# Will this change to a Trainium2 kernel pass its check?

The kernel runs 3 model parts in a row (jina, sd15, granite350) on the 8 cores of one Trainium2 chip. It is written with Tile and Bass and kept as a source tree under src/, which a build step joins into one file. The check builds it, runs it in the instruction-level simulator with the race detector on, and compares the outputs with a reference. The source before the change passes.

## The change

~~~diff
--- a/src/common/arena.py
+++ b/src/common/arena.py
@@ -40,7 +40,11 @@
         names, Space.named = Space.named, set()
         return [t[:] for t in [*self.tensors, self.psum] if t.name in names]
     def banks(self, k):
-        k.tr = Ring(k, "psum", lambda p: [p[:, i, :].bitcast(BF) for i in (0, 1)])
-        k.mm = Ring(k, "psum", lambda p: [p[:, i, :] for i in (2, 3)])
-        k.acc = Ring(k, "psum", lambda p: [p[:, 4:6, :], p[:, 6:8, :]])
+        one = Ring(k, "psum", lambda p: [p[:, i, :] for i in range(4)])
+        two = Ring(k, "psum", lambda p: [p[:, 4:6, :], p[:, 6:8, :]])
+        low, high = one.part(0, 1), one.part(2, 3)
+        self.sets = {"all": (low, high, two), "main": (high, high, two.part(0)), "back": (low, low, two.part(1))}
+        self.use(k, "all")
+    def use(self, k, name):
+        k.tr, k.mm, k.acc = self.sets[name]
 
--- /dev/null
+++ b/src/common/background.py
@@ -0,0 +1,26 @@
+class Background:
+    def __init__(self, k):
+        self.k, self.threads, self.turn = k, [], 0
+    def add(self, *threads):
+        self.threads += threads
+    def fill(self, n=1):
+        k = self.k
+        for _ in range(n):
+            if not self.threads:
+                return
+            i = self.turn % len(self.threads)
+            k.arena.use(k, "back")
+            try:
+                next(self.threads[i])
+                self.turn += 1
+            except StopIteration:
+                self.threads.pop(i)
+            k.arena.use(k, "main")
+    def finish(self):
+        while self.threads:
+            self.fill()
+def run(steps, between=None):
+    for _ in steps:
+        if between:
+            between()
+
--- a/src/common/blocks.py
+++ b/src/common/blocks.py
@@ -16,9 +16,9 @@
     for b, lane in enumerate((k.act, k.dve)):
         slot = k.tr.take(k.pe)
         k.pe.wait(*ready[b])
-        read = k.pe.mark(turn(k, slot.ap, src, range(cut[b], cut[b + 1]), n))
+        read = k.pe.mark(turn(k, slot.bf, src, range(cut[b], cut[b + 1]), n))
         lane.wait(read)
-        tick = copy(k, lane, out(b), slot.ap[:, : n * (cut[b + 1] - cut[b])].rearrange("p (c t) -> p c t", t=n))
+        tick = copy(k, lane, out(b), slot.bf[:, : n * (cut[b + 1] - cut[b])].rearrange("p (c t) -> p c t", t=n))
         slot.free = (tick,)
         moved.append(tick)
     return (read,), moved
--- a/src/common/consts.py
+++ b/src/common/consts.py
@@ -44,8 +44,8 @@
     nc = k.nc
     slot = k.tr.take(k.pe)
     k.pe.wait(*k.flat_in, k.ident_in)
-    k.dve.wait(k.pe.mark(nc.tensor.transpose(slot.ap[:, :128], k.flat, k.ident)))
-    k.cols_in = k.dve.mark(nc.vector.tensor_copy(out=k.cols, in_=slot.ap[:, :128]))
+    k.dve.wait(k.pe.mark(nc.tensor.transpose(slot.bf[:, :128], k.flat, k.ident)))
+    k.cols_in = k.dve.mark(nc.vector.tensor_copy(out=k.cols, in_=slot.bf[:, :128]))
     slot.free = (k.cols_in,)
 def column(k, name, i=0, n=128):
     c = k.col[name] + i
--- a/src/common/order.py
+++ b/src/common/order.py
@@ -1,4 +1,5 @@
-from src.common.base import Space
+from copy import copy
+from src.common.base import BF, Space
 class Lane:
     def __init__(self, k, eng, name):
         self.eng, self.sem, self.n, self.seen = eng, k.tc.alloc_semaphore(f"lane_{name}"), 0, {}
@@ -18,10 +19,17 @@
 class Slot:
     def __init__(self, ap):
         self.ap, self.free = ap, ()
+    @property
+    def bf(self):
+        return self.ap.bitcast(BF)
 class Ring:
     def __init__(self, space, name, cut=None):
         self.tensor = space.tensors[name]
         self.slots, self.at = [Slot(ap) for ap in (cut(self.tensor[:]) if cut else [self.tensor[:]])], -1
+    def part(self, *which):
+        other = copy(self)
+        other.slots, other.at = [self.slots[i] for i in which], -1
+        return other
     def take(self, *lanes):
         Space.named.add(self.tensor.name)
         self.at += 1
--- a/src/granite/attend.py
+++ b/src/granite/attend.py
@@ -23,9 +23,9 @@
     dn = k.dve.mark(nc.vector.tensor_scalar(out=g.gdn[:, t, :], in0=k.ident, scalar1=st.ap[:, 3:4], scalar2=None, op0=ALU.mult))
     tr = k.tr.take(k.pe)
     k.pe.wait(tick)
-    done = k.pe.mark(turn(k, tr.ap, p.ap, range(2), 128))
+    done = k.pe.mark(turn(k, tr.bf, p.ap, range(2), 128))
     k.act.wait(done)
-    tick = copy(k, k.act, g.gpT[:, t], tr.ap[:, 0:256].rearrange("p (s c) -> p s c", s=2))
+    tick = copy(k, k.act, g.gpT[:, t], tr.bf[:, 0:256].rearrange("p (s c) -> p s c", s=2))
     tr.free, st.free, p.free = (tick,), (dn,), (done,)
     return tick, dn
 def mixing(k, ready):
--- a/src/granite/keys.py
+++ b/src/granite/keys.py
@@ -6,9 +6,9 @@
     k.pe.wait(*g.in_["k"], k.ident_in)
     for a in range(4):
         for s in range(2):
-            mm = nc.tensor.transpose(tr.ap[:, 256 * a + 128 * s : 256 * a + 128 * s + 128], g.gkc[:, 4 * i + a, s, :], k.ident)
+            mm = nc.tensor.transpose(tr.bf[:, 256 * a + 128 * s : 256 * a + 128 * s + 128], g.gkc[:, 4 * i + a, s, :], k.ident)
     lane.wait(k.pe.mark(mm), *after)
-    g.keys_in = copy(k, lane, g.gkT[:, 4 * i : 4 * i + 4, 0:S], tr.ap.rearrange("p (a s) -> p a s", a=4))
+    g.keys_in = copy(k, lane, g.gkT[:, 4 * i : 4 * i + 4, 0:S], tr.bf.rearrange("p (a s) -> p a s", a=4))
     tr.free = (g.keys_in,)
 def clear_queries(k, after):
     k.pool.wait(*after)
--- a/src/granite/qkv.py
+++ b/src/granite/qkv.py
@@ -21,8 +21,8 @@
     st.free = (tick,)
     tr = k.tr.take(k.pe)
     k.pe.wait(tick)
-    k.dve.wait(k.pe.mark(turn(k, tr.ap, g.gxn, range(5), N)))
-    tick = copy(k, k.dve, g.gxT, tr.ap[:, : 5 * N].rearrange("p (c t) -> p c t", c=5))
+    k.dve.wait(k.pe.mark(turn(k, tr.bf, g.gxn, range(5), N)))
+    tick = copy(k, k.dve, g.gxT, tr.bf[:, : 5 * N].rearrange("p (c t) -> p c t", c=5))
     tr.free = (tick,)
     mm = k.mm.take(k.pe)
     k.pe.wait(tick, g.gain_in)
@@ -45,15 +45,15 @@
     tr = k.tr.take(k.pe)
     k.pe.wait(done)
     for n in range(5):
-        inst = nc.tensor.transpose(tr.ap[:, N * n : N * n + N], g.gqd[:, n].rearrange("p d e -> p (d e)"), k.ident[:N, :N])
+        inst = nc.tensor.transpose(tr.bf[:, N * n : N * n + N], g.gqd[:, n].rearrange("p d e -> p (d e)"), k.ident[:N, :N])
     done = k.pe.mark(inst)
     g.new_in = []
     for par, lane in enumerate((k.act, k.dve)):
         lo = E * par
         rows = g.gqb[lo : lo + E].rearrange("p t i c -> p (t i c)")
         dst = bass.AP(tensor=rows.tensor, offset=rows.offset + 4 * par, ap=[list(rows.ap[0]), [2048, 2], [136, 16], [1, 4]])
-        src = tr.ap[lo : lo + E, 0:256].rearrange("p (h t i w) -> p t i h w", h=4, t=2, w=2)[:, :, :, :, par]
-        key = tr.ap[lo : lo + E, 256:320].rearrange("p (i w) -> p i w", w=2)[:, :, par : par + 1]
+        src = tr.bf[lo : lo + E, 0:256].rearrange("p (h t i w) -> p t i h w", h=4, t=2, w=2)[:, :, :, :, par]
+        key = tr.bf[lo : lo + E, 256:320].rearrange("p (i w) -> p i w", w=2)[:, :, par : par + 1]
         lane.wait(done, g.clear_in)
         for t in range(2):
             one = bass.AP(tensor=dst.tensor, offset=dst.offset + 2048 * t, ap=[list(dst.ap[0]), [136, 16], [1, 4]])
--- a/src/jina/attend.py
+++ b/src/jina/attend.py
@@ -58,12 +58,12 @@
     nc, j = k.nc, k.j
     ta, tc = k.tr.take(k.pe), k.tr.take(k.pe)
     k.pe.wait(tick)
-    k.act.wait(k.pe.mark(nc.tensor.transpose(ta.ap[:, 0:128], mix.ap[:, 0:128], k.ident)))
-    done = k.pe.mark(nc.tensor.transpose(tc.ap[:64, 0:128], mix.ap[:, 128:192], k.ident))
+    k.act.wait(k.pe.mark(nc.tensor.transpose(ta.bf[:, 0:128], mix.ap[:, 0:128], k.ident)))
+    done = k.pe.mark(nc.tensor.transpose(tc.bf[:64, 0:128], mix.ap[:, 128:192], k.ident))
     mix.free = (done,)
     k.dve.wait(done, k.cols_in)
-    a = k.act.mark(nc.scalar.activation(out=j.jmab[:, t, :], in_=ta.ap[:, 0:128], func=ACTF.Identity, bias=column(k, "jina_b_v", 0)))
-    c = k.dve.mark(nc.vector.tensor_scalar(out=j.jmc[:, t, :], in0=tc.ap[:64, 0:128], scalar1=column(k, "jina_b_v", 1, 64), scalar2=None, op0=ALU.add))
+    a = k.act.mark(nc.scalar.activation(out=j.jmab[:, t, :], in_=ta.bf[:, 0:128], func=ACTF.Identity, bias=column(k, "jina_b_v", 0)))
+    c = k.dve.mark(nc.vector.tensor_scalar(out=j.jmc[:, t, :], in0=tc.bf[:64, 0:128], scalar1=column(k, "jina_b_v", 1, 64), scalar2=None, op0=ALU.add))
     ta.free, tc.free = (a,), (c,)
     return a, c
 def tile(k, t):
--- a/src/jina/qkv.py
+++ b/src/jina/qkv.py
@@ -12,10 +12,10 @@
     j = k.j
     slot = k.tr.take(k.pe)
     k.pe.wait(k.ident_in, j.x_in[t])
-    done = k.pe.mark(turn(k, slot.ap, (j.jx if t < 3 else j.jx_other)[:, t % 3, :], range(KT), 128))
+    done = k.pe.mark(turn(k, slot.bf, (j.jx if t < 3 else j.jx_other)[:, t % 3, :], range(KT), 128))
     lane = k.dve if t % 2 else k.act
     lane.wait(done)
-    j.xT_in[t] = copy(k, lane, j.jxT[:, :, 128 * t : 128 * t + 128], slot.ap[:, : 128 * KT].rearrange("p (c t) -> p c t", c=KT))
+    j.xT_in[t] = copy(k, lane, j.jxT[:, :, 128 * t : 128 * t + 128], slot.bf[:, : 128 * KT].rearrange("p (c t) -> p c t", c=KT))
     slot.free = (j.xT_in[t],)
 def values(k, t):
     j = k.j
--- a/src/sd15/attend.py
+++ b/src/sd15/attend.py
@@ -6,8 +6,8 @@
     s = k.s
     tr = k.tr.take(k.pe)
     k.pe.wait(k.ident_in, s.w_in["mem"])
-    k.act.wait(k.pe.mark(turn(k, tr.ap, s.smem, range(6), 128)))
-    tick = copy(k, k.act, s.smT, tr.ap[:, :C].rearrange("p (c t) -> p c t", c=6))
+    k.act.wait(k.pe.mark(turn(k, tr.bf, s.smem, range(6), 128)))
+    tick = copy(k, k.act, s.smT, tr.bf[:, :C].rearrange("p (c t) -> p c t", c=6))
     tr.free = (tick,)
     mm = k.mm.take(k.pe)
     k.pe.wait(tick, s.w_in["wck"], s.w_in["wcv"])
@@ -62,11 +62,11 @@
     tr, pT = k.tr.take(k.pe), s.pT.take(k.dve)
     k.pe.wait(tick)
     for h in range(HEADS):
-        inst = turn(k, tr.ap[:, n * h :], w[:, h, :], range(nb), 128)
+        inst = turn(k, tr.bf[:, n * h :], w[:, h, :], range(nb), 128)
     done = k.pe.mark(inst)
     p.free = (done,)
     k.dve.wait(done)
-    tick = copy(k, k.dve, pT.ap[:, : HEADS * nb, :], tr.ap[:, : HEADS * n].rearrange("p (b t) -> p b t", t=128))
+    tick = copy(k, k.dve, pT.ap[:, : HEADS * nb, :], tr.bf[:, : HEADS * n].rearrange("p (b t) -> p b t", t=128))
     tr.free = (tick,)
     mm = k.mm.take(k.pe)
     k.pe.wait(tick)
--- a/src/sd15/first.py
+++ b/src/sd15/first.py
@@ -26,8 +26,8 @@
     for t, lane in enumerate((k.act, k.dve)):
         tr = k.tr.take(k.pe)
         k.pe.wait(arrived)
-        lane.wait(k.pe.mark(turn(k, tr.ap, s.sh[:, t, :], range(KT), 128)))
-        tick = copy(k, lane, s.shT[:, :, 128 * t : 128 * t + 128], tr.ap[:, : 128 * KT].rearrange("p (c t) -> p c t", c=KT))
+        lane.wait(k.pe.mark(turn(k, tr.bf, s.sh[:, t, :], range(KT), 128)))
+        tick = copy(k, lane, s.shT[:, :, 128 * t : 128 * t + 128], tr.bf[:, : 128 * KT].rearrange("p (c t) -> p c t", c=KT))
         tr.free = (tick,)
         ticks.append(tick)
     return ticks
~~~

## Review

The diff rewrites Arena.banks so that rings k.tr, k.mm and k.acc are swapped by Arena.use, and adds a Background class that nothing in the diff calls. Which lines of src/ use these rings, Background, fill, arena.use or banks, and which line uses slot.ap from k.tr without the new bf property?

~~~text
$ grep -rnE 'k\.(tr|mm|acc)\b|Background|\.fill\(|arena|banks|background' src
src/schedule.py:3:from src.common.arena import Arena
src/schedule.py:103:        k.arena = Arena(k, stack)
src/schedule.py:105:            k.arena.fill(space, plan)
src/schedule.py:106:        k.arena.banks(k)
src/common/section.py:12:    k.arena.named()
src/common/section.py:17:        done[fin, len(k.lanes)] = k.arena.named()
src/common/arena.py:21:        stack.enter_context(k.nc.sbuf_tensor("arena", [128, SIZE // 4], F32))
src/common/arena.py:23:        self.psum = stack.enter_context(k.nc.psum_tensor("banks", [128, 8, 512], F32))
src/common/arena.py:42:    def banks(self, k):
src/common/arena.py:43:        k.tr = Ring(k, "psum", lambda p: [p[:, i, :].bitcast(BF) for i in (0, 1)])
src/common/arena.py:44:        k.mm = Ring(k, "psum", lambda p: [p[:, i, :] for i in (2, 3)])
src/common/arena.py:45:        k.acc = Ring(k, "psum", lambda p: [p[:, 4:6, :], p[:, 6:8, :]])
src/common/consts.py:45:    slot = k.tr.take(k.pe)
src/common/blocks.py:17:        slot = k.tr.take(k.pe)
src/jina/proj.py:8:    acc = k.acc.take(k.pe)
src/jina/finish.py:8:    acc = k.acc.take(k.pe)
src/jina/ffn.py:9:    mm = k.mm.take(k.pe)
src/jina/ffn.py:24:    acc = k.acc.take(k.pe)
src/jina/attend.py:24:    acc = k.acc.take(k.pe)
src/jina/attend.py:59:    ta, tc = k.tr.take(k.pe), k.tr.take(k.pe)
src/jina/attend.py:74:    out = k.mm.take(k.pe), j.mix.take(k.act)
src/jina/qkv.py:13:    slot = k.tr.take(k.pe)
src/jina/qkv.py:22:    slot = k.mm.take(k.pe)
src/jina/qkv.py:31:        slot = k.mm.take(k.pe)
src/jina/qkv.py:41:        slot = k.mm.take(k.pe)
src/sd15/first.py:27:        tr = k.tr.take(k.pe)
src/sd15/output.py:7:    acc = k.acc.take(k.pe)
src/sd15/ffn.py:7:    mm = k.mm.take(k.pe)
src/sd15/ffn.py:20:    acc = k.acc.take(k.pe)
src/sd15/ffn.py:39:        acc = k.acc.take(k.pe)
src/sd15/attend.py:7:    tr = k.tr.take(k.pe)
src/sd15/attend.py:12:    mm = k.mm.take(k.pe)
src/sd15/attend.py:23:    mm = k.mm.take(k.pe)
src/sd15/attend.py:33:    mm = k.mm.take(k.pe)
src/sd15/attend.py:43:    mm = k.mm.take(k.pe)
src/sd15/attend.py:53:    mm = k.mm.take(k.pe)
src/sd15/attend.py:62:    tr, pT = k.tr.take(k.pe), s.pT.take(k.dve)
src/sd15/attend.py:71:    mm = k.mm.take(k.pe)
src/build.py:3:The modules import each other as usual, by full path: "from src.common.arena import place", "from src.common import arena".
src/granite/ffn.py:9:    acc = k.acc.take(k.pe)
(51 lines in all)
~~~

The grep listed arena.py lines 43-45, schedule.py line 106 and users in every stage, but was cut at 40 of 51 lines, so its list is incomplete; it shows no Background caller. build.py line 3 says modules import by full path. The diff adds "from copy import copy" in order.py, while blocks.py calls a function copy. How does the join treat names of different modules?

~~~text
$ cat -n src/build.py | sed -n '1,80p'
1	"""Joins the modules under src/ into the graded kernel file: python src/build.py [output file].
2	
3	The modules import each other as usual, by full path: "from src.common.arena import place", "from src.common import arena".
4	The walk starts at src/main.py. In the joined file each module's top-level names get the module's path as a prefix, so two
5	modules may use the same name. Not supported: "import *", imports of src modules inside a function, look-ups of a
6	module's names by string (globals(), getattr on a module), assignments to another module's names.
7	"""
8	import ast
9	import json
10	import sys
11	from pathlib import Path
12	
13	SRC = Path(__file__).resolve().parent
14	NAME = (SRC / "NAME").read_text().strip()
15	FUNCS = (ast.FunctionDef, ast.AsyncFunctionDef, ast.Lambda)
16	COMPS = (ast.ListComp, ast.SetComp, ast.DictComp, ast.GeneratorExp)
17	
18	
19	def path_of(module):
20	    return SRC.parent / (module.replace(".", "/") + ".py")
21	
22	
23	def bound(nodes):
24	    """Names that these statements bind in their own scope."""
25	    out, todo = set(), list(nodes)
26	    while todo:
27	        n = todo.pop()
28	        if isinstance(n, (ast.FunctionDef, ast.AsyncFunctionDef, ast.ClassDef)):
29	            out.add(n.name)
30	        elif isinstance(n, (ast.Import, ast.ImportFrom)):
31	            out |= {(a.asname or a.name).split(".")[0] for a in n.names}
32	        elif isinstance(n, COMPS):
33	            todo += [x for x in ast.walk(n) if isinstance(x, ast.NamedExpr)]
34	        elif not isinstance(n, ast.Lambda):
35	            if isinstance(n, ast.Name) and not isinstance(n.ctx, ast.Load):
36	                out.add(n.id)
37	            if isinstance(n, (ast.ExceptHandler, ast.MatchAs, ast.MatchStar)) and n.name:
38	                out.add(n.name)
39	            todo += ast.iter_child_nodes(n)
40	    return out
41	
42	
43	class Module:
44	    def __init__(self, name):
45	        self.name, self.text = name, path_of(name).read_text()
46	        self.tree = ast.parse(self.text, str(path_of(name)))
47	        self.prefix = "" if name == "src.main" else name.removeprefix("src.").replace(".", "_") + "__"
48	        self.names, self.modules, self.drop, self.edits, self.strong, self.futures = {}, {}, [], [], set(), []
49	        for n in ast.walk(self.tree):
50	            ours = isinstance(n, ast.ImportFrom) and (n.level or (n.module or "").split(".")[0] == "src")
51	            ours = ours or isinstance(n, ast.Import) and any(a.name.split(".")[0] == "src" for a in n.names)
52	            if ours and (n not in self.tree.body or getattr(n, "level", 0)):
53	                sys.exit(f"{path_of(name)}:{n.lineno}: import src modules at the top of the file, by full path")
54	            if ours:
55	                self.drop.append(n)
56	                for a in n.names:
57	                    if isinstance(n, ast.Import):
58	                        if not a.asname:
59	                            sys.exit(f"{path_of(name)}:{n.lineno}: write 'import {a.name} as x'")
60	                        self.modules[a.asname] = a.name
61	                    elif path_of(f"{n.module}.{a.name}").exists():
62	                        self.modules[a.asname or a.name] = f"{n.module}.{a.name}"
63	                    else:
64	                        self.names[a.asname or a.name] = (n.module, a.name, n.lineno)
65	            elif isinstance(n, ast.ImportFrom) and n.module == "__future__":
66	                self.drop.append(n)
67	        self.own = bound(n for n in self.tree.body if n not in self.drop)
68	        self.imports = list(dict.fromkeys([m for m, _, _ in self.names.values()] + list(self.modules.values())))
69	
70	    def resolve(self, name, at):
71	        if name in self.own:
72	            return self.name, self.prefix + name
73	        if name not in self.names:
74	            sys.exit(f"{at}: {self.name} has no name {name}")
75	        module, there, line = self.names[name]
76	        return load(module).resolve(there, f"{path_of(self.name)}:{line}")
77	
78	    def edit(self, line, col, old, new):
79	        if new != old:
80	            self.edits.append((line, col, old, new))
~~~

The first grep left open who else defines or imports the name copy, which the diff now also binds in order.py through the standard library. Which lines of src/ define copy, import it or import names from order.py, and does any module take them with a star?

~~~text
$ grep -rnE 'def copy|import .*copy|common.order|import \*|def run|import .*\brun\b|^import' src
src/main.py:1:from src.schedule import run
src/schedule.py:99:def run(tc, ins, outs):
src/common/section.py:3:from src.common.order import Lane
src/common/arena.py:4:from src.common.order import Ring
src/common/consts.py:3:from src.common.order import Ring, split
src/common/blocks.py:10:def copy(k, lane, out, src):
src/jina/plan.py:2:from src.common.order import Ring, split
src/jina/ffn.py:2:from src.common.blocks import copy, product
src/jina/loads.py:1:import numpy as np
src/jina/qkv.py:2:from src.common.blocks import copy, product, turn
src/sd15/first.py:2:from src.common.blocks import copy, turn
src/sd15/output.py:3:from src.common.blocks import copy, product, turned_halves
src/sd15/plan.py:2:from src.common.order import Ring, split
src/sd15/ffn.py:2:from src.common.blocks import copy, product
src/sd15/attend.py:2:from src.common.blocks import copy, product, turn
src/build.py:5:modules may use the same name. Not supported: "import *", imports of src modules inside a function, look-ups of a
src/build.py:8:import ast
src/build.py:9:import json
src/build.py:10:import sys
src/granite/plan.py:2:from src.common.order import Ring, split
src/granite/ffn.py:2:from src.common.blocks import copy, product, turned_halves
src/granite/attend.py:2:from src.common.blocks import copy, turn
src/granite/qkv.py:3:from src.common.blocks import copy, product, turn
src/granite/keys.py:1:from src.common.blocks import copy
~~~

Lines 47, 67 and 72 of build.py showed that order.py's top-level non-src import counts as an own name with the module prefix, and the second list showed one def copy (blocks.py line 10) and no star import in the kernel. Still open: does the rewriting step rename the standard library import in order.py consistently, and also the name inside a method?

~~~text
$ cat -n src/build.py | sed -n '81,160p'
81	
82	    def visit(self, n, scopes, top):
83	        """scopes: the local names of the enclosing functions; top: whether n runs when the module is loaded."""
84	        local = lambda name: any(name in s for s in scopes)
85	        at = f"{path_of(self.name)}:{getattr(n, 'lineno', 0)}"
86	        if isinstance(n, ast.Attribute) and isinstance(n.value, ast.Name) and n.value.id in self.modules and not local(n.value.id):
87	            assert isinstance(n.ctx, ast.Load) and n.lineno == n.end_lineno, f"{at}: not supported"
88	            home, new = load(self.modules[n.value.id]).resolve(n.attr, at)
89	            self.edits.append((n.lineno, n.col_offset, n.end_col_offset, new))
90	            top and self.strong.add(home)
91	            return
92	        if isinstance(n, ast.Name):
93	            if not local(n.id) and (n.id in self.own or n.id in self.names):
94	                home, new = self.resolve(n.id, at)
95	                self.edit(n.lineno, n.col_offset, n.id, new)
96	                top and self.strong.add(home)
97	            return
98	        if isinstance(n, (ast.Import, ast.ImportFrom)):
99	            if not scopes and self.prefix:
100	                for a in n.names:
101	                    short = (a.asname or a.name).split(".")[0]
102	                    if a.asname or "." not in a.name:
103	                        self.edits.append((a.lineno, a.col_offset, a.end_col_offset, f"{a.name} as {self.prefix}{short}"))
104	                    else:
105	                        self.edits.append((a.lineno, a.col_offset, a.end_col_offset, f"{a.name}, {short} as {self.prefix}{short}"))
106	            return
107	        if isinstance(n, ast.Global):
108	            self.edits.append((n.lineno, n.col_offset, n.end_col_offset, "global " + ", ".join(self.prefix + x for x in n.names)))
109	            return
110	        if isinstance(n, (ast.FunctionDef, ast.AsyncFunctionDef, ast.ClassDef)) and not local(n.name) and n.name in self.own:
111	            line = self.text.split("\n")[n.lineno - 1].encode()
112	            self.edit(n.lineno, line.index(n.name.encode(), line.index(b"class " if isinstance(n, ast.ClassDef) else b"def ", n.col_offset) + 4), n.name, self.prefix + n.name)
113	        if isinstance(n, FUNCS):
114	            a = n.args
115	            args = [*a.posonlyargs, *a.args, *a.kwonlyargs, *filter(None, (a.vararg, a.kwarg))]
116	            outer = [*a.defaults, *filter(None, a.kw_defaults), *getattr(n, "decorator_list", ())]
117	            outer += [x for x in (*(y.annotation for y in args), getattr(n, "returns", None)) if x]
118	            for x in outer:
119	                self.visit(x, scopes, top)
120	            body = n.body if isinstance(n.body, list) else [n.body]
121	            mine = bound(body) | {x.arg for x in args}
122	            mine -= {g for x in ast.walk(n) if isinstance(x, ast.Global) for g in x.names}
123	            inner = [s for s in scopes if not isinstance(s, frozenset)] + [mine]
124	            for x in body:
125	                self.visit(x, inner, False)
126	        elif isinstance(n, ast.ClassDef):
127	            for x in (*n.bases, *n.keywords, *n.decorator_list):
128	                self.visit(x, scopes, top)
129	            for x in n.body:
130	                self.visit(x, [*scopes, frozenset(bound(n.body))], top)
131	        elif isinstance(n, COMPS):
132	            self.visit(n.generators[0].iter, scopes, top)
133	            mine = {x.id for g in n.generators for x in ast.walk(g.target) if isinstance(x, ast.Name)}
134	            inner = [s for s in scopes if not isinstance(s, frozenset)] + [mine]
135	            for x in ast.iter_child_nodes(n):
136	                if x is n.generators[0]:
137	                    for y in (x.target, *x.ifs):
138	                        self.visit(y, inner, top)
139	                else:
140	                    self.visit(x, inner, top)
141	        else:
142	            for x in ast.iter_child_nodes(n):
143	                self.visit(x, scopes, top)
144	
145	    def joined(self):
146	        lines = [x.encode() for x in self.text.rstrip("\n").split("\n")]
147	        for line, col, old, new in sorted(set(self.edits), reverse=True):
148	            end = old if isinstance(old, int) else col + len(old.encode())
149	            lines[line - 1] = lines[line - 1][:col] + new.encode() + lines[line - 1][end:]
150	        for n in self.drop:
151	            lines[n.lineno - 1 : n.end_lineno] = [b""] * (n.end_lineno - n.lineno + 1)
152	        return [x.decode() for x in lines]
153	
154	
155	LOADED = {}
156	
157	
158	def load(name):
159	    if name not in LOADED:
160	        if not path_of(name).exists():
~~~

The diff adds Ring.part, which shallow-copies a ring and lists Slot objects, and a bf property on Slot. Which wait does Ring.take insert, when is Slot.free read, and which state of Ring would the copy share or reset?

~~~text
$ cat -n src/common/order.py | sed -n '1,50p'
1	from src.common.base import Space
2	class Lane:
3	    def __init__(self, k, eng, name):
4	        self.eng, self.sem, self.n, self.seen = eng, k.tc.alloc_semaphore(f"lane_{name}"), 0, {}
5	    def mark(self, inst):
6	        inst.then_inc(self.sem, 1)
7	        self.n += 1
8	        return self.sem, self.n
9	    def wait(self, *ticks):
10	        for sem, n in ticks:
11	            if self.seen.get(sem.name, 0) < n:
12	                self.eng.wait_ge(sem, n)
13	                self.seen[sem.name] = n
14	    def then(self, inst):
15	        tick = self.mark(inst)
16	        self.wait(tick)
17	        return tick
18	class Slot:
19	    def __init__(self, ap):
20	        self.ap, self.free = ap, ()
21	class Ring:
22	    def __init__(self, space, name, cut=None):
23	        self.tensor = space.tensors[name]
24	        self.slots, self.at = [Slot(ap) for ap in (cut(self.tensor[:]) if cut else [self.tensor[:]])], -1
25	    def take(self, *lanes):
26	        Space.named.add(self.tensor.name)
27	        self.at += 1
28	        slot = self.slots[self.at % len(self.slots)]
29	        for lane in lanes:
30	            lane.wait(*slot.free)
31	        return slot
32	def split(n):
33	    return lambda ap: [ap[:, i] for i in range(n)]
~~~

The diff edits Arena.banks and keeps Space.named, and the first grep put the psum tensor at arena.py line 23. How does the arena place the tensors, what is the shape and type of the psum tensor given to the rings, and how does named() report what a section used?

~~~text
$ cat -n src/common/arena.py | sed -n '1,46p'
1	from contextlib import ExitStack
2	from concourse import mybir
3	from src.common.base import BF, F32, Space
4	from src.common.order import Ring
5	ZONES = {
6	    "keep": (0, 31488),
7	    "att": (31488, 33792),
8	    "pro": (65280, 16896),
9	    "ffn": (82176, 54528),
10	    "short": (136704, 20736),
11	    "sd": (157440, 55296),
12	    "gcache": (31488, 33792), "gturn": (65280, 16896), "gffn": (82176, 54528),
13	    "sact": (136704, 13824), "sfirst": (150528, 6912), "slate": (150528, 6912),
14	    "gqkv": (157440, 15040), "gact": (172480, 11840),
15	}
16	SIZE = 212736
17	class Arena:
18	    def __init__(self, k, stack: ExitStack):
19	        self.nc, self.tensors = k.nc, []
20	        self.base = -(-k.nc.sbuf_base // 32) * 32
21	        stack.enter_context(k.nc.sbuf_tensor("arena", [128, SIZE // 4], F32))
22	        self.used = {z: 0 for z in ZONES}
23	        self.psum = stack.enter_context(k.nc.psum_tensor("banks", [128, 8, 512], F32))
24	        k.tensors["psum"] = self.psum
25	    def place(self, space, zone, name, shape, dtype):
26	        first, size = ZONES[zone]
27	        at = self.used[zone]
28	        n = mybir.dt.size(dtype)
29	        for d in shape[1:]:
30	            n *= d
31	        self.used[zone] = at + -(-n // 32) * 32
32	        assert self.used[zone] <= size, f"zone {zone} is full at {name}: {self.used[zone]}"
33	        t = self.nc.alloc_sbuf_tensor_at(name, list(shape), dtype, offset=self.base + first + at)
34	        self.tensors.append(t)
35	        space.tensors[name] = t
36	    def fill(self, space, plan):
37	        for zone, name, shape, dtype in plan:
38	            self.place(space, zone, name, shape, dtype)
39	    def named(self):
40	        names, Space.named = Space.named, set()
41	        return [t[:] for t in [*self.tensors, self.psum] if t.name in names]
42	    def banks(self, k):
43	        k.tr = Ring(k, "psum", lambda p: [p[:, i, :].bitcast(BF) for i in (0, 1)])
44	        k.mm = Ring(k, "psum", lambda p: [p[:, i, :] for i in (2, 3)])
45	        k.acc = Ring(k, "psum", lambda p: [p[:, 4:6, :], p[:, 6:8, :]])
~~~

The first grep showed that schedule.py lines 103-106 build the arena and call banks. In which order do the stages run there, and does anything after line 106 switch the rings or start a background thread?

~~~text
$ cat -n src/schedule.py | sed -n '60,130p'
60	    qT = sattend.queries(k, s.swq, (*turned, s.w_in["wq"]))
61	    v = sattend.values(k, (*turned, s.w_in["wv"]))
62	    tick = sattend.attend(k, s.skT, lambda r: s.sv[:, r, :], 256, (kT, qT, v), s.smix)
63	    send(k, port["srm"], HALF, sattend.moves(k, s.smix, s.srm), (tick,))
64	    gloads.later(k, over)
65	    for i in range(4):
66	        keys.turned(k, i, k.dve if i % 2 else k.act, over)
67	    ticks, kept = output.output(k, s.srm, s.swo, "sd15_b_o", s.sx, s.sg_c, s.sb_c,
68	                                (port["srm"].here(), port["sx"].here(), s.w_in["wo"], s.w_in["b_o"]), (s.w_in["g_c"], s.w_in["b_c"]))
69	    gloads.projections(k, last(k))
70	    qT = sattend.queries(k, s.swcq, (*ticks, s.w_in["wcq"]))
71	    tick = sattend.attend(k, s.skTm, lambda r: s.svm, 128, (qT, s.mem_in), s.smixc)
72	    send(k, port["src"], HALF, sattend.moves(k, s.smixc, s.src), (tick,))
73	    for i in range(4, 8):
74	        keys.turned(k, i, k.dve if i % 2 else k.act, over)
75	    ticks, kept = output.output(k, s.src, s.swco, "sd15_b_co", s.sx2, s.sg_m, s.sb_m,
76	                                (port["src"].here(), kept, s.w_in["wco"], s.w_in["b_co"]), (s.w_in["g_m"], s.w_in["b_m"]))
77	    keys.clear_queries(k, last(k))
78	    keys.rotation(k)
79	    keys.gain(k)
80	    for m in range(sconfig.FM):
81	        hidden = sffn.up(k, m, ticks)
82	    send(k, port["srs"], HALF, sffn.moves(k), sffn.down(k, hidden, kept))
83	    odd, rows = sffn.total(k, port["srs"].here())
84	    send(k, port["gx"], HALF, sffn.moves_odd(k), odd)
85	    send(k, port["y1"], ONE, sffn.moves_rows(k), rows, senders=8)
86	def granite(k):
87	    port = k.port
88	    gqkv.project(k, port["gx"].here())
89	    gqkv.rotate(k)
90	    gqkv.new_values(k)
91	    got = [gattend.scores(k, t) for t in range(2)]
92	    ready = [gattend.weights(k, t, *got[t]) for t in range(2)]
93	    send(k, port["grm"], HALF, gattend.moves(k), gattend.mixing(k, ready))
94	    gffn.output(k, port["grm"].here())
95	    hidden = [gffn.up(k, b) for b in range(2)]
96	    send(k, port["grs"], HALF, gffn.moves(k), (gffn.down(k, hidden),))
97	    send(k, port["y2"], ONE, gffn.moves_rows(k), gffn.total(k, port["grs"].here()), senders=8)
98	    exchange.settle(k)
99	def run(tc, ins, outs):
100	    k = Kit(tc, ins, outs)
101	    with ExitStack() as stack:
102	        k.alu = ALU
103	        k.arena = Arena(k, stack)
104	        for space, plan in ((k, consts.PLAN), (k.j, jplan.PLAN), (k.s, splan.PLAN), (k.g, gplan.PLAN)):
105	            k.arena.fill(space, plan)
106	        k.arena.banks(k)
107	        jplan.rings(k)
108	        splan.rings(k)
109	        gplan.rings(k)
110	        consts.rings(k)
111	        for i, out in enumerate(outs):
112	            setattr(k, f"y{i}", k.nc.dram_tensor(f"rows_{i}", list(out.shape), BF))
113	        lanes(k)
114	        k.stream = Stream(k)
115	        exchange.ports(k, PORTS)
116	        with section(k, "jina"):
117	            start(k)
118	            jina(k)
119	        with section(k, "sd15"):
120	            sd15(k)
121	        with section(k, "granite"):
122	            granite(k)
123	        for i in range(3):
124	            deliver(k, f"y{i}", k.port[f"y{i}"], getattr(k, f"y{i}"), outs[i])
~~~

build.py lines 98-106 and 92-97 rename the standard import and its uses with one prefix; order.py lines 25-31 wait on slot.free and count self.at; arena.py lines 42-45 cut banks 0-7; schedule.py lines 103-124 call banks once and switch nothing. Which granite, consts and helper lines beyond the cut list take from tr, mm or acc, and in which form is the slot read?

~~~text
$ grep -rnE '(tr|slot|ta|tc)\.ap|(tr|mm|acc)\.take|\.slots|\.at\b|\.use\(' src
src/common/order.py:24:        self.slots, self.at = [Slot(ap) for ap in (cut(self.tensor[:]) if cut else [self.tensor[:]])], -1
src/common/order.py:27:        self.at += 1
src/common/order.py:28:        slot = self.slots[self.at % len(self.slots)]
src/common/consts.py:45:    slot = k.tr.take(k.pe)
src/common/consts.py:47:    k.dve.wait(k.pe.mark(nc.tensor.transpose(slot.ap[:, :128], k.flat, k.ident)))
src/common/consts.py:48:    k.cols_in = k.dve.mark(nc.vector.tensor_copy(out=k.cols, in_=slot.ap[:, :128]))
src/common/blocks.py:17:        slot = k.tr.take(k.pe)
src/common/blocks.py:19:        read = k.pe.mark(turn(k, slot.ap, src, range(cut[b], cut[b + 1]), n))
src/common/blocks.py:21:        tick = copy(k, lane, out(b), slot.ap[:, : n * (cut[b + 1] - cut[b])].rearrange("p (c t) -> p c t", t=n))
src/jina/proj.py:8:    acc = k.acc.take(k.pe)
src/jina/finish.py:8:    acc = k.acc.take(k.pe)
src/jina/ffn.py:9:    mm = k.mm.take(k.pe)
src/jina/ffn.py:24:    acc = k.acc.take(k.pe)
src/jina/attend.py:12:    j.gap_in = k.act.mark(k.nc.scalar.activation(out=slot.ap, in_=j.jposk, func=ACTF.Abs, bias=j.jposq[:, t : t + 1]))
src/jina/attend.py:18:    tick = k.pool.mark(k.nc.gpsimd.tensor_scalar(out=slot.ap, in0=j.gap_slot.ap, scalar1=j.jslopef[:, hd : hd + 1], scalar2=None, op0=ALU.mult))
src/jina/attend.py:24:    acc = k.acc.take(k.pe)
src/jina/attend.py:33:    tick = k.dve.mark(nc.vector.tensor_tensor_reduce(out=s.ap.rearrange("p (b n) -> p b n", b=2), in0=acc.ap[:, :, :384], in1=bslot.ap.rearrange("p (b n) -> p b n", b=2),
src/jina/attend.py:59:    ta, tc = k.tr.take(k.pe), k.tr.take(k.pe)
src/jina/attend.py:61:    k.act.wait(k.pe.mark(nc.tensor.transpose(ta.ap[:, 0:128], mix.ap[:, 0:128], k.ident)))
src/jina/attend.py:62:    done = k.pe.mark(nc.tensor.transpose(tc.ap[:64, 0:128], mix.ap[:, 128:192], k.ident))
src/jina/attend.py:65:    a = k.act.mark(nc.scalar.activation(out=j.jmab[:, t, :], in_=ta.ap[:, 0:128], func=ACTF.Identity, bias=column(k, "jina_b_v", 0)))
src/jina/attend.py:66:    c = k.dve.mark(nc.vector.tensor_scalar(out=j.jmc[:, t, :], in0=tc.ap[:64, 0:128], scalar1=column(k, "jina_b_v", 1, 64), scalar2=None, op0=ALU.add))
src/jina/attend.py:74:    out = k.mm.take(k.pe), j.mix.take(k.act)
src/jina/qkv.py:13:    slot = k.tr.take(k.pe)
src/jina/qkv.py:15:    done = k.pe.mark(turn(k, slot.ap, (j.jx if t < 3 else j.jx_other)[:, t % 3, :], range(KT), 128))
src/jina/qkv.py:18:    j.xT_in[t] = copy(k, lane, j.jxT[:, :, 128 * t : 128 * t + 128], slot.ap[:, : 128 * KT].rearrange("p (c t) -> p c t", c=KT))
src/jina/qkv.py:22:    slot = k.mm.take(k.pe)
src/jina/qkv.py:24:    done = k.pe.mark(product(k, slot.ap[:, :192], [(j.jxT[:, i, 128 * t : 128 * t + 128], j.jwv[:, i, :]) for i in range(KT)]))
src/jina/qkv.py:26:    j.v_in = copy(k, k.dve, j.jv[:, t, :], slot.ap[:, :192])
src/jina/qkv.py:31:        slot = k.mm.take(k.pe)
src/jina/qkv.py:33:        done = k.pe.mark(product(k, slot.ap[:m, :OWN], [(j.jwk[:, i, at : at + m], j.jxT[:, i, OWN * half : OWN * half + OWN]) for i in range(KT)]))
src/jina/qkv.py:35:        j.k_in = k.act.mark(k.nc.scalar.activation(out=j.jkT[:m, c, OWN * half : OWN * half + OWN], in_=slot.ap[:m, :OWN], func=ACTF.Identity,
src/jina/qkv.py:41:        slot = k.mm.take(k.pe)
src/jina/qkv.py:43:        done = k.pe.mark(product(k, slot.ap[:m, : hi - lo], [(j.jwq[:, i, at : at + m], j.jxT[:, i, lo:hi]) for i in range(KT)]))
src/jina/qkv.py:45:        j.q_in = k.act.mark(k.nc.scalar.activation(out=j.jqT[:m, c, lo:hi], in_=slot.ap[:m, : hi - lo], func=ACTF.Identity,
src/sd15/first.py:27:        tr = k.tr.take(k.pe)
src/sd15/first.py:29:        lane.wait(k.pe.mark(turn(k, tr.ap, s.sh[:, t, :], range(KT), 128)))
src/sd15/first.py:30:        tick = copy(k, lane, s.shT[:, :, 128 * t : 128 * t + 128], tr.ap[:, : 128 * KT].rearrange("p (c t) -> p c t", c=KT))
src/sd15/output.py:7:    acc = k.acc.take(k.pe)
src/sd15/ffn.py:7:    mm = k.mm.take(k.pe)
(75 lines in all)
~~~

arena.py lines 39-41 return whole tensors by name, and the copied rings keep the same tensor object. The first grep showed section.py lines 12 and 17 calling named(). What does a section do with that list, and does it depend on the Ring objects that part() copies?

~~~text
$ cat -n src/common/section.py | sed -n '1,50p'
1	from contextlib import contextmanager
2	from src.common.base import ENG
3	from src.common.order import Lane
4	def lanes(k):
5	    nc = k.nc
6	    k.pe, k.act, k.dve = Lane(k, nc.tensor, "pe"), Lane(k, nc.scalar, "act"), Lane(k, nc.vector, "dve")
7	    k.pool, k.sp = Lane(k, nc.gpsimd, "pool"), Lane(k, nc.sync, "sp")
8	    k.lanes = (k.pe, k.act, k.dve, k.pool, k.sp)
9	@contextmanager
10	def section(k, name):
11	    fin, done = k.tc.alloc_semaphore(f"fin_{name}"), {}
12	    k.arena.named()
13	    with k.tc.tile_critical(name=name, done=done):
14	        yield
15	        for lane in k.lanes:
16	            lane.eng.drain().then_inc(fin, 1)
17	        done[fin, len(k.lanes)] = k.arena.named()
18	def deliver(k, name, port, rows, out):
19	    nc, tc = k.nc, k.tc
20	    here = tc.alloc_semaphore(f"here_{name}")
21	    tc.no_sync_barrier()
22	    with tc.tile_critical(name=f"await_{name}", done={(here, 1): [rows[:, :]]}):
23	        for arm in nc.sync.switch_core_id(n=128):
24	            if arm.logical % 8 == 0:
25	                nc.sync.wait_ge(*port.here())
26	        nc.sync.clobber_nop([nc.sync.lower_ap(rows[:, :])])
27	        nc.sync.nop().then_inc(here, 1)
28	    tc.no_sync_barrier()
29	    for arm in tc.SwitchCoreId([ENG.SP], n=128):
30	        if arm.logical % 8 == 0:
31	            nc.sync.dma_start(out=out[:, :], in_=rows[:, :])
~~~

Hunk one in blocks.py moves turned_halves from slot.ap to slot.bf. Does turn, product or copy in that file read the slot's type or shape in a way that the later bitcast would change?

~~~text
$ cat -n src/common/blocks.py | sed -n '1,40p'
1	def product(k, out, pairs, opens=True, closes=True):
2	    last = len(pairs) - 1
3	    for i, (a, b) in enumerate(pairs):
4	        mm = k.nc.tensor.matmul(out, lhsT=a, rhs=b, start=opens and i == 0, stop=closes and i == last)
5	    return mm
6	def turn(k, out, src, blocks, n, width=128):
7	    for i, c in enumerate(blocks):
8	        mm = k.nc.tensor.transpose(out[:width, n * i : n * i + n], src[:n, width * c : width * c + width], k.ident[:n, :n])
9	    return mm
10	def copy(k, lane, out, src):
11	    if lane is k.act:
12	        return lane.mark(k.nc.scalar.copy(out=out, in_=src))
13	    return lane.mark(k.nc.vector.tensor_copy(out=out, in_=src))
14	def turned_halves(k, src, out, ready=((), ()), blocks=6, n=128):
15	    moved, cut = [], (0, -(-blocks // 2), blocks)
16	    for b, lane in enumerate((k.act, k.dve)):
17	        slot = k.tr.take(k.pe)
18	        k.pe.wait(*ready[b])
19	        read = k.pe.mark(turn(k, slot.ap, src, range(cut[b], cut[b + 1]), n))
20	        lane.wait(read)
21	        tick = copy(k, lane, out(b), slot.ap[:, : n * (cut[b + 1] - cut[b])].rearrange("p (c t) -> p c t", t=n))
22	        slot.free = (tick,)
23	        moved.append(tick)
24	    return (read,), moved
~~~

That cut list (40 of 75 lines) did not show all of granite and sd15; section.py lines 12-17 use tensors by name, no Ring; blocks.py lines 6-9 write the transposes to slices of the given view. Which remaining granite lines take from tr, mm or acc, and does one transpose into or read a tr slot through ap that no hunk changes?

~~~text
$ grep -rnE '\btr\b|transpose|turn\(|(mm|acc)\.take|slot\.ap' src/granite
src/granite/ffn.py:9:    acc = k.acc.take(k.pe)
src/granite/ffn.py:30:    mm = k.mm.take(k.pe)
src/granite/ffn.py:46:    acc = k.acc.take(k.pe)
src/granite/ffn.py:63:    acc = k.acc.take(k.pe)
src/granite/attend.py:6:    mm = k.mm.take(k.pe)
src/granite/attend.py:24:    tr = k.tr.take(k.pe)
src/granite/attend.py:26:    done = k.pe.mark(turn(k, tr.ap, p.ap, range(2), 128))
src/granite/attend.py:28:    tick = copy(k, k.act, g.gpT[:, t], tr.ap[:, 0:256].rearrange("p (s c) -> p s c", s=2))
src/granite/attend.py:29:    tr.free, st.free, p.free = (tick,), (dn,), (done,)
src/granite/attend.py:33:    mm = k.mm.take(k.pe)
src/granite/qkv.py:22:    tr = k.tr.take(k.pe)
src/granite/qkv.py:24:    k.dve.wait(k.pe.mark(turn(k, tr.ap, g.gxn, range(5), N)))
src/granite/qkv.py:25:    tick = copy(k, k.dve, g.gxT, tr.ap[:, : 5 * N].rearrange("p (c t) -> p c t", c=5))
src/granite/qkv.py:26:    tr.free = (tick,)
src/granite/qkv.py:27:    mm = k.mm.take(k.pe)
src/granite/qkv.py:45:    tr = k.tr.take(k.pe)
src/granite/qkv.py:48:        inst = nc.tensor.transpose(tr.ap[:, N * n : N * n + N], g.gqd[:, n].rearrange("p d e -> p (d e)"), k.ident[:N, :N])
src/granite/qkv.py:55:        src = tr.ap[lo : lo + E, 0:256].rearrange("p (h t i w) -> p t i h w", h=4, t=2, w=2)[:, :, :, :, par]
src/granite/qkv.py:56:        key = tr.ap[lo : lo + E, 256:320].rearrange("p (i w) -> p i w", w=2)[:, :, par : par + 1]
src/granite/qkv.py:65:    tr.free = tuple(g.new_in)
src/granite/qkv.py:68:    mm = k.mm.take(k.pe)
src/granite/keys.py:5:    tr = k.tr.take(k.pe)
src/granite/keys.py:9:            mm = nc.tensor.transpose(tr.ap[:, 256 * a + 128 * s : 256 * a + 128 * s + 128], g.gkc[:, 4 * i + a, s, :], k.ident)
src/granite/keys.py:11:    g.keys_in = copy(k, lane, g.gkT[:, 4 * i : 4 * i + 4, 0:S], tr.ap.rearrange("p (a s) -> p a s", a=4))
src/granite/keys.py:12:    tr.free = (g.keys_in,)
~~~

The same cut list ended at sd15/ffn.py line 7, so the tail of sd15 stays unread. Which sd15 lines transpose into a tr slot or read it, are all of them in the hunks for sd15/attend.py and sd15/first.py, and where is each slot's free tick set?

~~~text
$ grep -rnE '\btr\b|transpose|turn\(|(mm|acc)\.(take|free)|slot\.ap' src/sd15
src/sd15/first.py:27:        tr = k.tr.take(k.pe)
src/sd15/first.py:29:        lane.wait(k.pe.mark(turn(k, tr.ap, s.sh[:, t, :], range(KT), 128)))
src/sd15/first.py:30:        tick = copy(k, lane, s.shT[:, :, 128 * t : 128 * t + 128], tr.ap[:, : 128 * KT].rearrange("p (c t) -> p c t", c=KT))
src/sd15/first.py:31:        tr.free = (tick,)
src/sd15/output.py:7:    acc = k.acc.take(k.pe)
src/sd15/output.py:23:    acc.free = (kept,)
src/sd15/ffn.py:7:    mm = k.mm.take(k.pe)
src/sd15/ffn.py:16:    mm.free = g.free = (tick,)
src/sd15/ffn.py:20:    acc = k.acc.take(k.pe)
src/sd15/ffn.py:29:    acc.free = tuple(ticks)
src/sd15/ffn.py:39:        acc = k.acc.take(k.pe)
src/sd15/ffn.py:46:        acc.free = tuple(moved)
src/sd15/attend.py:7:    tr = k.tr.take(k.pe)
src/sd15/attend.py:9:    k.act.wait(k.pe.mark(turn(k, tr.ap, s.smem, range(6), 128)))
src/sd15/attend.py:10:    tick = copy(k, k.act, s.smT, tr.ap[:, :C].rearrange("p (c t) -> p c t", c=6))
src/sd15/attend.py:11:    tr.free = (tick,)
src/sd15/attend.py:12:    mm = k.mm.take(k.pe)
src/sd15/attend.py:20:    mm.free = (s.mem_in,)
src/sd15/attend.py:23:    mm = k.mm.take(k.pe)
src/sd15/attend.py:29:    mm.free = (tick,)
src/sd15/attend.py:33:    mm = k.mm.take(k.pe)
src/sd15/attend.py:39:    mm.free = (tick,)
src/sd15/attend.py:43:    mm = k.mm.take(k.pe)
src/sd15/attend.py:49:    mm.free = (tick,)
src/sd15/attend.py:53:    mm = k.mm.take(k.pe)
src/sd15/attend.py:61:    mm.free, st.free = (read,), (tick,)
src/sd15/attend.py:62:    tr, pT = k.tr.take(k.pe), s.pT.take(k.dve)
src/sd15/attend.py:65:        inst = turn(k, tr.ap[:, n * h :], w[:, h, :], range(nb), 128)
src/sd15/attend.py:69:    tick = copy(k, k.dve, pT.ap[:, : HEADS * nb, :], tr.ap[:, : HEADS * n].rearrange("p (b t) -> p b t", t=128))
src/sd15/attend.py:70:    tr.free = (tick,)
src/sd15/attend.py:71:    mm = k.mm.take(k.pe)
src/sd15/attend.py:79:    mm.free = (tick,)
~~~

Yes for both folders: the sd15 and granite lists are complete, and each tr.ap line in them has a hunk that moves it to tr.bf, with tr.free set at the lines shown. The bitcast code and base.py stay unread. Does the check agree that the bank rings behave as before?

## Verdict

1. Arena.banks now cuts banks 0-3 into one ring and derives low and high from it with Ring.part, which serve as tr and mm in "all"; acc there is a second ring over 4:6 and 6:8. schedule.py line 106 calls banks once; its lines 107-124 and the unchanged stages switch nothing, and the diff adds no caller of Background. Only the set "all" is likely ever in use.
2. Shared banks: before, tr held banks 0-1, mm 2-3, acc 4:6 and 6:8 (arena.py 43-45). In "all", low is 0-1, high is 2-3, two is unchanged. The sets "main" and "back", in each of which tr and mm are one ring, likely lie idle.
3. Lost waits: order.py 25-31 waits on slot.free of slots[at % len]. In "all", low and high have two slots each and at = -1, as tr and mm had before, and one itself is taken by nobody in the diff. Order and waits of each ring stay.
4. Type: the bitcast to BF moves from banks to Slot.bf. Hunks cover the tr users at consts.py 47-48, blocks.py 19-21, jina/attend.py 61-66, jina/qkv.py 15-18 and the sd15 and granite lines. A repeated bitcast likely gives the same view; its code was not read.
5. Names: build.py 98-106 and 92-97 prefix the standard copy apart from blocks.py's copy. BF is exported by base, as arena.py line 3 shows.
6. Completion: section.py 12-17 lists tensors by name; part keeps the tensor.
The bitcast weighs most, and likely comes out harmless.

Forecast: passes.

## The check

~~~text
tile_stack_jina_sd15_granite350.py: 34 modules, 1357 lines
Relative error of output 0 in the simulator: 4.293e-03
Relative error of output 1 in the simulator: 7.690e-03
Relative error of output 2 in the simulator: 8.048e-03
1 passed
~~~

## What the pass rests on

The check passed with relative errors of 4.293e-03, 7.690e-03 and 8.048e-03, as the verdict said. The change rests on low and high naming disjoint banks. In jina/qkv.py, does a function read an mm slot while a later transpose takes a tr slot with no other wait on that read?

~~~text
$ cat -n src/jina/qkv.py | sed -n '1,50p'
1	from src.common.base import ACTF, ALU
2	from src.common.blocks import copy, product, turn
3	from src.common.consts import column
4	from src.jina.config import KT, OWN, SCALE
5	MS = ((0, 0, 128), (1, 128, 64))
6	def prepare(k):
7	    c = k.col["jina_b_q"]
8	    k.dve.wait(k.cols_in)
9	    k.j.bq_in = k.dve.mark(k.nc.vector.tensor_scalar(out=k.cols[:, c : c + 2], in0=k.cols[:, c : c + 2], scalar1=-SCALE, scalar2=None, op0=ALU.mult))
10	    k.j.xT_in = [None] * 6
11	def tile(k, t):
12	    j = k.j
13	    slot = k.tr.take(k.pe)
14	    k.pe.wait(k.ident_in, j.x_in[t])
15	    done = k.pe.mark(turn(k, slot.bf, (j.jx if t < 3 else j.jx_other)[:, t % 3, :], range(KT), 128))
16	    lane = k.dve if t % 2 else k.act
17	    lane.wait(done)
18	    j.xT_in[t] = copy(k, lane, j.jxT[:, :, 128 * t : 128 * t + 128], slot.bf[:, : 128 * KT].rearrange("p (c t) -> p c t", c=KT))
19	    slot.free = (j.xT_in[t],)
20	def values(k, t):
21	    j = k.j
22	    slot = k.mm.take(k.pe)
23	    k.pe.wait(j.w_in["v"], j.xT_in[t])
24	    done = k.pe.mark(product(k, slot.ap[:, :192], [(j.jxT[:, i, 128 * t : 128 * t + 128], j.jwv[:, i, :]) for i in range(KT)]))
25	    k.dve.wait(done)
26	    j.v_in = copy(k, k.dve, j.jv[:, t, :], slot.ap[:, :192])
27	    slot.free = (j.v_in,)
28	def keys(k, half):
29	    j = k.j
30	    for c, at, m in MS:
31	        slot = k.mm.take(k.pe)
32	        k.pe.wait(j.w_in["k"], *j.xT_in[3 * half : 3 * half + 3])
33	        done = k.pe.mark(product(k, slot.ap[:m, :OWN], [(j.jwk[:, i, at : at + m], j.jxT[:, i, OWN * half : OWN * half + OWN]) for i in range(KT)]))
34	        k.act.wait(done, k.cols_in)
35	        j.k_in = k.act.mark(k.nc.scalar.activation(out=j.jkT[:m, c, OWN * half : OWN * half + OWN], in_=slot.ap[:m, :OWN], func=ACTF.Identity,
36	                                                   bias=column(k, "jina_b_k", c, m)))
37	        slot.free = (j.k_in,)
38	def queries(k, lo, hi):
39	    j = k.j
40	    for c, at, m in MS:
41	        slot = k.mm.take(k.pe)
42	        k.pe.wait(j.w_in["q"], *j.xT_in[lo // 128 : hi // 128])
43	        done = k.pe.mark(product(k, slot.ap[:m, : hi - lo], [(j.jwq[:, i, at : at + m], j.jxT[:, i, lo:hi]) for i in range(KT)]))
44	        k.act.wait(done, j.bq_in)
45	        j.q_in = k.act.mark(k.nc.scalar.activation(out=j.jqT[:m, c, lo:hi], in_=slot.ap[:m, : hi - lo], func=ACTF.Identity,
46	                                                   scale=-SCALE, bias=column(k, "jina_b_q", c, m)))
47	        slot.free = (j.q_in,)
~~~

The lines of schedule.py read so far began at line 60, so the jina order is open. In which order does the schedule emit the transposes, values, keys and queries of jina, and which mm or tr user follows which?

~~~text
$ cat -n src/schedule.py | sed -n '18,60p'
18	    k.nc.scalar.preload_act_table_set("natural_log_exp_and_others")
19	    attend.slopes(k)
20	    consts.turn_vectors(k)
21	def jina(k):
22	    j, port = k.j, k.port
23	    qkv.prepare(k)
24	    for t in range(6):
25	        qkv.tile(k, t)
26	        if t:
27	            qkv.values(k, t - 1)
28	        if t == 3:
29	            qkv.queries(k, 0, 128)
30	            qkv.keys(k, 0)
31	    qkv.values(k, 5)
32	    qkv.keys(k, 1)
33	    qkv.queries(k, 128, 384)
34	    sloads.middle(k, (j.q_in, j.k_in, j.v_in))
35	    for ts in ((0,), (1, 2)):
36	        for t in ts:
37	            ticks = attend.tile(k, t)
38	            send(k, port[f"jm{t}"], HALF, attend.moves(k, t), ticks)
39	        ready = [x for t in ts for x in proj.tile(k, t, port[f"jm{t}"].here())]
40	        for m in range(jconfig.FM):
41	            hidden = ffn.up(k, m, 128 * ts[0], 128 * ts[-1] + 128, ready)
42	        for t in ts:
43	            send(k, port[f"js{t}"], HALF, ffn.moves(k, t), ffn.down(k, t, hidden))
44	        out = j.jy0 if ts[0] == 0 else j.jy12
45	        done = finish.tiles(k, ts, [port[f"js{t}"].here() for t in ts], out)
46	        if ts[0] == 0:
47	            send(k, port["sh"], ALL, first.moves_normed(k), (first.normed(k, done),), senders=8)
48	            send(k, port["sx"], HALF, first.moves_rows(k))
49	        send(k, port["y0"], ONE, finish.moves_rows(k, ts, out), (done,), senders=8)
50	    sattend.memory(k)
51	    j.over = (k.pe.n, k.act.n, k.dve.n, k.pool.n)
52	def last(k):
53	    return tuple((lane.sem, lane.n) for lane in (k.pe, k.act, k.dve, k.pool))
54	def sd15(k):
55	    s, port = k.s, k.port
56	    over = last(k) + tuple(port[p].gone() for p in ("jm0", "jm1", "jm2", "js0", "js1", "js2", "y0", "sh", "sx"))
57	    gloads.caches(k, over)
58	    turned = first.turned(k, port["sh"].here())
59	    kT = sattend.keys(k, (*turned, s.w_in["wk"]))
60	    qT = sattend.queries(k, s.swq, (*turned, s.w_in["wq"]))
~~~

The order.py text printed earlier is the one before the change. What stands in arena.py now, and is one.part(2, 3) the call that keeps mm off the banks of tr?

~~~text
$ cat -n src/common/arena.py | sed -n '38,52p'
38	            self.place(space, zone, name, shape, dtype)
39	    def named(self):
40	        names, Space.named = Space.named, set()
41	        return [t[:] for t in [*self.tensors, self.psum] if t.name in names]
42	    def banks(self, k):
43	        one = Ring(k, "psum", lambda p: [p[:, i, :] for i in range(4)])
44	        two = Ring(k, "psum", lambda p: [p[:, 4:6, :], p[:, 6:8, :]])
45	        low, high = one.part(0, 1), one.part(2, 3)
46	        self.sets = {"all": (low, high, two), "main": (high, high, two.part(0)), "back": (low, low, two.part(1))}
47	        self.use(k, "all")
48	    def use(self, k, name):
49	        k.tr, k.mm, k.acc = self.sets[name]
~~~

Yes, arena.py line 45 takes mm from banks 2-3, and schedule.py lines 24-27 emit tile(t) then values(t - 1), whose waits at jina/qkv.py line 23 name the older xT_in tick. Lines 45-47 of arena.py give the set "all". What does the check report when mm has slots of its own over banks 0-1?

The safety rests on low and high naming disjoint banks, for take waits on the free ticks of the Slot it takes, not on those of another Slot over the same bank. The patch gives mm its own Slot objects over banks 0-1. consts.turn_vectors takes tr first, so tile(2) has tr bank 1 and values(1) has mm bank 1. values(1) waits on the v weights and xT_in[1] (jina/qkv.py 23), not on the copy of tile(2) on ACT, tick xT_in[2]. The PE product may then overwrite bank 1 while ACT reads the transpose.

~~~diff
--- a/src/common/arena.py
+++ b/src/common/arena.py
@@ -42,7 +42,7 @@
     def banks(self, k):
         one = Ring(k, "psum", lambda p: [p[:, i, :] for i in range(4)])
         two = Ring(k, "psum", lambda p: [p[:, 4:6, :], p[:, 6:8, :]])
-        low, high = one.part(0, 1), one.part(2, 3)
+        low, high = one.part(0, 1), Ring(k, "psum", lambda p: [p[:, i, :] for i in range(2)])
         self.sets = {"all": (low, high, two), "main": (high, high, two.part(0)), "back": (low, low, two.part(1))}
         self.use(k, "all")
     def use(self, k, name):
~~~

The build passes and the race detector stops the run with a RaceCondition on the banks tensor in jina, likely between a PE matmul of values and the ACT or DVE copy of a transpose.

~~~text
tile_stack_jina_sd15_granite350.py: 34 modules, 1357 lines
E   concourse.bass_interp.WorkerRaceCondition: Worker process crashed during simulation: 1 (exit code 1), 2 (exit code 1), 3 (exit code 1), 4 (exit code 1), 5 (exit code 1), 6 (exit code 1), 7 (exit code 1), 8 (exit code 1)
E   Worker 1 raised bass_rust.PsumBankConflict: PSUM bank conflict (core 0): DVE READ(banks) and the earlier PE WRITE(banks) both use PSUM bank 0, partitions 0-31, and nothing orders them: the earlier instruction is PE instruction #15 and engine DVE is only synchronized with PE instructions through #13. Two engines may not access one 2048-byte PSUM bank within the same 32-partition quadrant at the same time, reads included and whether or not their bytes overlap (here partitions 0-127 on PE and 0-127 on DVE): the bank is one single-ported RAM per partition and the hardware does not arbitrate. On trn2 the NEFF runs to completion and NRT reports TRAINIUM_NC_ERROR_TYPE_PSUM_COLLISION (NRT_EXEC_COMPLETED_WITH_ERR, code 1004), a colliding read can return corrupted data and a colliding Activation or DVE write is mostly dropped; measured for every pairing of a PE write, an Activation read or write and a DVE read or write in one block, clean across quadrants and across banks. Order the two with a semaphore wait, or put them on different banks. (neuron-cc's scheduler fences such pairs, in a pa
E   Prior Instruction I-1895 :  PE Matmult out=[dt.float32@banks_set:[[4096, 128], [1, 192]]] in=[dt.bfloat16@timed_kernel/jwv_114_set+192:[[1152, 128], [1, 192]], dt.bfloat16@timed_kernel/jxT_111_set+768:[[4608, 128], [1, 128]]] start_tensor_calc=False stop_tensor_calc=False tile_size=(128, 128) tile_position=(0, 0)  layer=timed_kernel
E   Current Instruction I-1891 : DVE TensorCopy wait:S[lane_pe]>=3 out=[dt.bfloat16@timed_kernel/jxT_111_set+128:[[4608, 128], [768, 6], [1, 128]]] in=[dt.bfloat16@banks_set:[[8192, 128], [1, 768]]]  update:S[lane_dve]++1 layer=timed_kernel
E   Prior WRITE AP: PhysicalAccessPattern(ap=[[4096, 128], [1, 192]], offset=0, dtype=dt.float32, dynamic_ap_info=None, memref='banks', memsetref='banks_set', shape_register=None, bass_ap=None)
E   Current READ AP: PhysicalAccessPattern(ap=[[8192, 128], [1, 768]], offset=0, dtype=dt.bfloat16, dynamic_ap_info=None, memref='banks', memsetref='banks_set', shape_register=None, bass_ap=None)
E   Prior Instruction Traceback:
E     File "test_sim_stack_jina_sd15_granite350.py", line 1161, in test_tile_stack_jina_sd15_granite350
E       _rtest()
E     File "test_sim_stack_jina_sd15_granite350.py", line 867, in test_tile_stack_jina_sd15_granite350
E       _ret = tile_stack_jina_sd15_granite350_kernel(tc, ins, outs)
E     File "src/main.py:8, in tile_stack_jina_sd15_granite350_kernel
E       schedule__run(tc, ins, outs)
E     File "src/schedule.py:118, in schedule__run
E       schedule__jina(k)
E     File "src/schedule.py:27, in schedule__jina
E       jina_qkv__values(k, t - 1)
E     File "src/jina/qkv.py:24, in jina_qkv__values
E       done = k.pe.mark(common_blocks__product(k, slot.ap[:, :192], [(j.jxT[:, i, 128 * t : 128 * t + 128], j.jwv[:, i, :]) for i in range(jina_config__KT)]))
E     File "src/common/blocks.py:4, in common_blocks__product
E       mm = k.nc.tensor.matmul(out, lhsT=a, rhs=b, start=opens and i == 0, stop=closes and i == last)
E   Current Instruction Traceback:
E     File "test_sim_stack_jina_sd15_granite350.py", line 1161, in test_tile_stack_jina_sd15_granite350
E       _rtest()
E     File "test_sim_stack_jina_sd15_granite350.py", line 867, in test_tile_stack_jina_sd15_granite350
E       _ret = tile_stack_jina_sd15_granite350_kernel(tc, ins, outs)
E     File "src/main.py:8, in tile_stack_jina_sd15_granite350_kernel
E       schedule__run(tc, ins, outs)
E     File "src/schedule.py:118, in schedule__run
E       schedule__jina(k)
E     File "src/schedule.py:25, in schedule__jina
E       jina_qkv__tile(k, t)
E     File "src/jina/qkv.py:18, in jina_qkv__tile
E       j.xT_in[t] = common_blocks__copy(k, lane, j.jxT[:, :, 128 * t : 128 * t + 128], slot.bf[:, : 128 * jina_config__KT].rearrange("p (c t) -> p c t", c=jina_config__KT))
E     File "src/common/blocks.py:13, in common_blocks__copy
E       return lane.mark(k.nc.vector.tensor_copy(out=out, in_=src))
E   (The other workers' errors are in this exception's `raised`, and on stderr.)
1 failed
~~~

## Why

In src/common/arena.py the set "all" gives tr banks 0-1, mm banks 2-3 and acc 4:6 and 6:8, as before. In the diff only Background.fill switches to "back" and "main", and nothing there calls it from a stage. The check passed. With mm slots of their own over banks 0-1, the run stopped with WorkerRaceCondition, worker 1 raising PsumBankConflict: the PE product of values(0) and the DVE copy of tile(1) used bank 0 with nothing ordering them. This bears out that jina relies on mm Slots whose banks tr does not use; the runs do not isolate the moved bitcast or Ring.part.

In these runs tr and mm held on separate banks, and failed on shared banks with separate Slot objects, whose free ticks did not order the reported pair.

Read before the verdict: src/build.py:1-80, src/build.py:81-160, src/common/order.py:1-50, src/common/arena.py:1-46, src/schedule.py:60-130, src/common/section.py:1-50, src/common/blocks.py:1-40.
